# Will this change to a Trainium2 kernel pass its check?

The kernel runs 3 model parts in a row (sdxl, openelm, qwen317) on the 8 cores of one Trainium2 chip. It is written with Tile and Bass and kept as a source tree under src/, which a build step joins into one file. The check builds it, runs it in the instruction-level simulator with the race detector on, and compares the outputs with a reference. The source before the change passes.

## The change

~~~diff
--- a/src/common/warm.py
+++ b/src/common/warm.py
@@ -1,7 +1,7 @@
-def warm(s, n, stage):
+def warm(s, n, stage, use="spare"):
     ident = s.k.t["ident"]
     moving = ident[:, :].unsqueeze(1).broadcast_to([128, 4, 128])
-    bank = s.k.t.bank(stage, "spare")
+    bank = s.k.t.bank(stage, use)
     for _ in range(n):
         s.pe.eng.matmul(bank, ident[:, :], moving, start=True, stop=True)
 
--- a/src/openelm/attn.py
+++ b/src/openelm/attn.py
@@ -53,9 +53,9 @@
     with section(k, "openelm_attn") as s:
         for lane in (s.act, s.dve):
             s.early(lane, reads=(k.pair[0], k.pair[1]), writes=("ste", "e_P"))
-        warm(s, 8, "e_attn")
+        warm(s, 10, "e_attn")
         n = project(s, attend(s))
-        d, _ = norm_turn(s, t.bank("e_attn", "sums")[:, 0:384], n, t["e_hS"], "openelm_g_m", t.bank("e_attn", "small"), t.bank("e_attn", "rows_turned"))
+        d, _ = norm_turn(s, t.bank("e_attn", "sums")[:, 0:384], n, t["e_hS"], "openelm_g_m", t.bank("e_attn", "small"), t.bank("e_attn", "rows_turned"), "e_attn")
         s.ready(s.dve, d, t["e_hS"])
         s.finished(s.pe, *(t[x] for x in ("e_qT", "kvR", "ident", "identf", "pair4", "e_mask", "e_v", "e_P", "e_PT", "e_mT", "e_wo", "resid", "e_xn", "ste")), *k.pair)
         s.finished(s.act, *(t[x] for x in ("e_P", "ste", "e_PT", "e_mT", "e_xn", "epsc")), *k.pair)
--- a/src/openelm/hand_over.py
+++ b/src/openelm/hand_over.py
@@ -1,4 +1,5 @@
 from src.common.order import section
+from src.common.warm import warm
 from src.openelm import qkv
 from src.openelm.rows import intake
 from src.sdxl import ffn
@@ -18,6 +19,7 @@
         s.early(s.pe, reads=("e_wq", "e_wkv"))
         s.seal(s.act)
         n = qkv.project(s, intake(s))
+        warm(s, 10, "e_intake")
         qkv.turn(s, qkv.rotate(s, n))
         s.finished(s.pe, *(t[x] for x in ("ident", "pair4", "y0", "e_hT", "e_wq", "e_wkv", "e_rot", "e_xn", "ste")), *k.pair)
         s.finished(s.act, *(t[x] for x in ("e_xn", "ste", "epsc", "e_q5", "e_sq")), *k.pair)
--- a/src/qwen317/ffn.py
+++ b/src/qwen317/ffn.py
@@ -65,7 +65,7 @@
         s.early(s.act, reads=("vecs1",), writes=("q_hT", "q_sil"))
         s.early(s.dve, reads=("vecs1",), writes=("q_hT", "q_hn"))
         s.seal(s.act, s.dve)
-        warm(s, 9, "q_ffn")
+        warm(s, 12, "q_ffn")
         down(s, *up(s, gains(s)))
         s.finished(s.pe, t["q_hT"], t["q_wg"], t["q_wu"], t["q_hn"], t["q_hid"], t["q_wdn"], t["ident"])
         s.finished(s.act, t["q_hR"], t["q_hT"], t["vecs1"], t["q_sil"], t["epsc"], *k.pair)
--- a/src/qwen317/intake.py
+++ b/src/qwen317/intake.py
@@ -15,7 +15,7 @@
         pe.wait(dve, n)
         ps = t.bank("q_intake", "picked")
         n = pick(s, ps, t["y1"], [slice(32 * q, 32 * q + 32) for q in range(4)], PIECES)
-        v, m, _ = rms_turn(s, ps, n, t["q_xn"], t["ste"], t.bank("q_intake", "small"), t.bank("q_intake", "turned"), EPS)
+        v, m, _ = rms_turn(s, ps, n, t["q_xn"], t["ste"], t.bank("q_intake", "small"), t.bank("q_intake", "turned"), EPS, "q_intake")
         out = t["q_hS"][:].rearrange("p (j q) n -> p j q n", j=4)
         dve.wait(pe, m)
         for j in range(4):
--- a/src/qwen317/plan.py
+++ b/src/qwen317/plan.py
@@ -1,6 +1,6 @@
 from src.common.arena import F32, BF16
 BANKS = {
-    "q_intake": [("picked", (2,), ()), ("small", (3,), ()), ("turned", (4,), ())],
+    "q_intake": [("picked", (2,), ()), ("small", (3,), ()), ("turned", (4,), ()), ("spare", (5,), ())],
     "q_ffn": [("gated", (0, 1, 2, 3), ()), ("turned", (4, 5), ()), ("spare", (7,), ()), ("down", (6, 7, 0, 1), ("gated", "spare"))],
     "q_sum": [("sums", (2, 3), ()), ("spare", (4,), ())],
 }
--- a/src/sdxl/attn.py
+++ b/src/sdxl/attn.py
@@ -109,6 +109,7 @@
         heads.project(0, (1,))
         heads.project(0, (2,))
         heads.project(1, (0, 1, 2))
+        warm(s, 4, "attn", "idle")
         s.finished(s.pe, "qT", "kTo", "kTr", "qT2", "kTo2", "kTr2", "vo", "vr", "P", "PT", "ident", "mixS", "s_wo", "memT", "s_wckv")
         s.seal(s.act, s.dve)
         s.finished(s.act, "P", "PT", "mixS", "st2", "epsc", *k.pair)
--- a/src/sdxl/plan.py
+++ b/src/sdxl/plan.py
@@ -3,7 +3,7 @@
     "ln1": [("turned", (0, 1, 2), ()), ("vectors", (7,), ()), ("spare", (6,), ())],
     "qkv": [("spare", (6,), ()), ("k", (4, 5), ()), ("v", (7, 0), ()), ("q", (1, 2), ()), ("last", (3,), ()), ("mem", (4, 5), ("k",))],
     "attn": [("scores", (0, 1), ()), ("turned", (2, 3), ()), ("mixed", (4, 5, 4), ()), ("spare", (7,), ()), ("product", (6,), ()),
-             ("out0", (0, 1, 7), ("scores", "spare")), ("out1", (3, 5, 6), ("turned", "mixed", "product"))],
+             ("out0", (0, 1, 7), ("scores", "spare")), ("out1", (3, 5, 6), ("turned", "mixed", "product")), ("idle", (2,), ("turned",))],
     "rows": [("sums", (0, 1), ()), ("spread", (2, 3, 4, 5), ()), ("vectors", (7,), ()), ("small", (2,), ("spread",)),
              ("turned", (3, 2), ("spread", "small")), ("spare", (6,), ())],
     "cross": [("keys_turned", (7, 6), ()), ("queries", (4, 5, 7), ("keys_turned",)), ("scores", (0, 1, 2), ()),
~~~

## Review

The diff adds dummy matmuls through warm in several sections and passes a new last argument to norm_turn and rms_turn. Which files define and call warm, norm_turn and rms_turn, and where are bank and the bank tables handled?

~~~text
$ grep -rnE 'warm\(|norm_turn|rms_turn|def bank|BANKS|def finished|def early|def seal' src
src/sdxl/cross.py:16:    warm(s, 6, "cross")
src/sdxl/cross.py:86:    warm(s, 3, "cross")
src/sdxl/attn.py:89:        warm(s, 8, "attn")
src/sdxl/attn.py:94:                warm(s, 1 + u % 2, "attn")
src/sdxl/attn.py:102:        warm(s, 3, "attn")
src/sdxl/rows.py:18:            warm(s, 4, "rows")
src/sdxl/rows.py:24:    warm(s, 5, "rows")
src/sdxl/rows.py:54:        warm(s, 6, "rows")
src/sdxl/plan.py:2:BANKS = {
src/sdxl/ffn.py:38:        warm(s, 22, "ffn")
src/sdxl/ffn.py:57:    warm(s, 10, "sum")
src/sdxl/qkv.py:12:        warm(s, 2, "qkv")
src/sdxl/ln1.py:42:    warm(s, 22, "ln1")
src/qwen317/intake.py:3:from src.common.quarter import pick, rms_turn
src/qwen317/intake.py:18:        v, m, _ = rms_turn(s, ps, n, t["q_xn"], t["ste"], t.bank("q_intake", "small"), t.bank("q_intake", "turned"), EPS)
src/qwen317/plan.py:2:BANKS = {
src/qwen317/ffn.py:68:        warm(s, 9, "q_ffn")
src/qwen317/ffn.py:86:        warm(s, 8, "q_sum")
src/schedule.py:12:    for table in (s_plan.BANKS, e_plan.BANKS, q_plan.BANKS):
src/common/quarter.py:8:def rms_turn(s, ps, n, xn, st, small, bank, eps, stage=None):
src/common/quarter.py:12:    idle = (lambda n: warm(s, n, stage)) if stage else lambda n: None
src/common/warm.py:1:def warm(s, n, stage):
src/common/arena.py:19:    def banks(self, stage, use):
src/common/arena.py:21:    def bank(self, stage, use, i=0):
src/common/order.py:35:    def finished(self, lane, *tensors):
src/common/order.py:37:    def early(self, lane, reads=(), writes=()):
src/common/order.py:41:    def seal(self, *lanes):
src/common/fold.py:29:    warm(s, 5, stage)
src/common/fold.py:38:    put = beside() if beside else warm(s, 6, stage)
src/openelm/attn.py:6:from src.openelm.rows import norm_turn
src/openelm/attn.py:21:    warm(s, 3, "e_attn")
src/openelm/attn.py:34:        warm(s, 1, "e_attn")
src/openelm/attn.py:45:    warm(s, 1, "e_attn")
src/openelm/attn.py:56:        warm(s, 8, "e_attn")
src/openelm/attn.py:58:        d, _ = norm_turn(s, t.bank("e_attn", "sums")[:, 0:384], n, t["e_hS"], "openelm_g_m", t.bank("e_attn", "small"), t.bank("e_attn", "rows_turned"))
src/openelm/rows.py:3:from src.common.quarter import pick, rms_turn
src/openelm/rows.py:6:def norm_turn(s, ps, n, out, gain, small, bank, stage=None):
src/openelm/rows.py:8:    v, m, _ = rms_turn(s, ps, n, t["e_xn"], t["ste"], small, bank, EPS, stage)
src/openelm/rows.py:18:    return norm_turn(s, picked[:, 0:384], n, t["e_hT"], "openelm_g_a", t.bank("e_intake", "small"), t.bank("e_intake", "turned"),
src/openelm/plan.py:2:BANKS = {
(42 lines in all)
~~~

The grep places rms_turn at src/common/quarter.py line 8, with a stage argument that switches warm on at line 12, and norm_turn at src/openelm/rows.py line 6. Where inside rms_turn do the dummy matmuls run, and can they disturb the count that the caller waits on?

~~~text
$ cat -n src/common/quarter.py | sed -n '1,45p'
1	from src.common.arena import BF16
2	from src.common.kernel import Act, Alu
3	from src.common.warm import warm
4	def pick(s, ps, y, lanes, pieces):
5	    for q, a, lane, f, n in pieces:
6	        inst = s.pe.eng.matmul(ps[32 * q:32 * q + 32, a:a + n], s.k.t["ident"][:, lanes[lane]], y[:, f:f + n], start=True, stop=True)
7	    return s.pe.did(inst)
8	def rms_turn(s, ps, n, xn, st, small, bank, eps, stage=None):
9	    k, pe, act, dve = s.k, s.pe, s.act, s.dve
10	    width = ps.shape[-1]
11	    ss, r = st[:, 0:1], st[:, 1:2]
12	    idle = (lambda n: warm(s, n, stage)) if stage else lambda n: None
13	    act.wait(pe, n)
14	    idle(3)
15	    pe.wait(act, act.did(act.eng.activation(xn[:], ps, Act.Square, accum_out=ss)))
16	    act.wait(pe, pe.did(pe.eng.matmul(small[:, 0:1], k.t["pair4"][:, :], ss, start=True, stop=True)))
17	    idle(5)
18	    act.wait(act, act.did(act.eng.activation(r, small[:, 0:1], Act.Ln, scale=1.0 / (4 * width), bias=k.eps[eps])))
19	    dve.wait(act, act.did(act.eng.activation(r, r, Act.Exp, scale=-0.5)))
20	    m = dve.did(dve.eng.tensor_scalar(out=xn[:], in0=ps, scalar1=r, scalar2=None, op0=Alu.mult))
21	    pe.wait(dve, m)
22	    blocks = width // 128
23	    v = bank.bitcast(BF16)[:, 0:width].rearrange("p (j n) -> p j n", j=blocks)
24	    for j in range(blocks):
25	        inst = pe.eng.transpose(v[:, j, :], xn[:, j:width:blocks], k.t["ident"][:, :])
26	    turned = pe.did(inst)
27	    idle(3)
28	    return v, turned, m
~~~

The same grep shows the attention section of src/sdxl/attn.py, where the diff adds warm on the new idle bank after heads.project. Which matmuls, copies and waits use the turned bank and the out banks there?

~~~text
$ cat -n src/sdxl/attn.py | sed -n '1,80p'
1	from src.common.arena import BF16
2	from src.common.consts import make_pairs
3	from src.common.exchange import send_groups, sums_to_owners
4	from src.common.order import section
5	from src.common.softmax import divide, exponentials, minus_max
6	from src.common.warm import warm
7	from src.sdxl import cross_kv
8	from src.sdxl.config import SLOTS
9	class Heads:
10	    def __init__(self, s):
11	        self.s = s
12	        self.exp, self.norm, self.turned, self.put, self.mixes = {}, {}, {}, {}, {}
13	    def cols(self, u):
14	        st = self.s.k.t["st2"]
15	        return st[:, 3 * u:3 * u + 1], st[:, 3 * u + 1:3 * u + 2], st[:, 3 * u + 2:3 * u + 3]
16	    def scores(self, u):
17	        s, t = self.s, self.s.k.t
18	        hd, j = u // 2, u % 2
19	        i, rows, cols = hd // 2, slice(64 * (hd % 2), 64 * (hd % 2) + 64), slice(128 * j, 128 * j + 128)
20	        q, *keys = (t[x][:] for x in ("qT2", "kTo2", "kTr2")) if hd == 4 else (t[x][rows, i, :] for x in ("qT", "kTo", "kTr"))
21	        ps, (nmax, tot, _) = t.bank("attn", "scores", u % 2), self.cols(u)
22	        if u > 1:
23	            s.pe.wait(s.act, self.exp[u - 2])
24	        for half in range(2):
25	            inst = s.pe.eng.matmul(ps[:, 256 * half:256 * half + 256], q[:, cols], keys[half], start=True, stop=True)
26	        n = minus_max(s, s.pe.did(inst), ps, nmax)
27	        if u >= 4:
28	            s.act.wait(s.pe, self.turned[u - 4])
29	        self.exp[u] = exponentials(s, n, [ps], [t["P"][:, u % 4, :]], nmax, tot)
30	    def normalize(self, u):
31	        _, tot, inv = self.cols(u)
32	        self.norm[u] = divide(self.s, self.exp[u], [self.s.k.t["P"][:, u % 4, :]], tot, inv)
33	    def turn(self, u):
34	        s, t, hd, j = self.s, self.s.k.t, u // 2, u % 2
35	        pt = t.bank("attn", "turned", hd % 2).bitcast(BF16).rearrange("p (k n) -> p k n", k=4)
36	        s.pe.wait(s.dve, self.norm[u])
37	        if hd >= 2:
38	            s.pe.wait(*self.put[hd - 2])
39	        for kt in range(4):
40	            inst = s.pe.eng.transpose(pt[:, kt, 128 * j:128 * j + 128], t["P"][:, u % 4, 128 * kt:128 * kt + 128], t["ident"][:, :])
41	        self.turned[u] = s.pe.did(inst)
42	        if hd == 4:
43	            lane, cols = (s.act, s.dve)[j], slice(128 * j, 128 * j + 128)
44	            n = lane.take(s.pe, self.turned[u], t["PT"][:, 2, :, cols], pt[:, :, cols])
45	            if j:
46	                self.put[hd] = lane, n
47	            else:
48	                s.pe.wait(lane, n)
49	        elif j:
50	            lane = s.dve if hd % 2 else s.act
51	            if hd >= 2:
52	                lane.wait(s.pe, self.mixed)
53	            self.put[hd] = lane, lane.take(s.pe, self.turned[u], t["PT"][:, hd % 2], pt)
54	    def mix(self, i):
55	        s, t, m = self.s, self.s.k.t, SLOTS[i]
56	        heads = range(2 * i, 2 * i + m // 64)
57	        for hd in heads:
58	            s.pe.wait(*self.put[hd])
59	        mp = t.bank("attn", "mixed", i)[:, 0:256]
60	        for kt in range(4):
61	            v = (t["vo"], t["vr"])[kt // 2][:, kt % 2, :]
62	            for hd in heads:
63	                p = 64 * (hd % 2)
64	                inst = s.pe.eng.matmul(mp[p:p + 64, :], v[:, 64 * hd:64 * hd + 64], t["PT"][:, (0, 1, 0, 1, 2)[hd], kt, :], start=kt == 0, stop=kt == 3)
65	        self.mixed = s.pe.did(inst)
66	        order = lambda ap, axes: ap.rearrange(f"p ({axes}) -> p r m t", r=8, m=2)
67	        self.mixes[i] = s.act.take(s.pe, self.mixed, order(t["mixS"][0:m, i, :], "m r t"), order(mp[0:m, :], "r m t"))
68	    def project(self, m, slots):
69	        s, t, used = self.s, self.s.k.t, {}
70	        for n, ps in enumerate(t.banks("attn", f"out{m}")):
71	            a, width = 512 * n, min(512, 1280 - 512 * n)
72	            for i in slots:
73	                s.pe.wait(s.act, self.mixes[i])
74	                rows = SLOTS[i]
75	                inst = s.pe.eng.matmul(ps[:, 0:width], t["mixS"][0:rows, i, 128 * m:128 * m + 128], t["s_wo"][0:rows, i, a:a + width], start=i == 0, stop=i == 2)
76	            if slots[-1] == 2:
77	                lane = (s.dve, s.act)[(n + m) % 2]
78	                used[lane.name] = lane, lane.take(s.pe, s.pe.did(inst), t[f"opS{m}"][:, a:a + width], ps[:, 0:width])
79	        for lane, n in used.values():
80	            s.ready(lane, n, t[f"opS{m}"])
~~~

In rms_turn the warm calls sit at lines 14, 17 and 27, and each did at lines 15, 16 and 26 takes a named instruction; turn puts heads 0, 2 and 4 on turned index 0. In what order do mix, project and the new warm run in the section?

~~~text
$ cat -n src/sdxl/attn.py | sed -n '81,130p'
81	def run(k):
82	    with section(k, "attn") as s:
83	        for lane in (s.act, s.dve):
84	            s.early(lane, reads=(k.pair[0],), writes=("st2", "P"))
85	        make_pairs(s)
86	        heads, source = Heads(s), cross_kv.Products(s)
87	        heads.scores(0)
88	        heads.scores(1)
89	        warm(s, 8, "attn")
90	        heads.normalize(0)
91	        for u in range(2, 10):
92	            heads.scores(u)
93	            if u < 4:
94	                warm(s, 1 + u % 2, "attn")
95	            source.go((0, 0, 0, 0, 3, 3, 2, 3, 3, 2)[u])
96	            heads.normalize(u - 1)
97	            heads.turn(u - 2)
98	            if u == 6:
99	                heads.mix(0)
100	        heads.normalize(9)
101	        put = source.take()
102	        warm(s, 3, "attn")
103	        heads.turn(8)
104	        heads.mix(1)
105	        heads.turn(9)
106	        s.pe.wait(s.act, max(put, heads.exp[9]))
107	        heads.project(0, (0,))
108	        heads.mix(2)
109	        heads.project(0, (1,))
110	        heads.project(0, (2,))
111	        heads.project(1, (0, 1, 2))
112	        s.finished(s.pe, "qT", "kTo", "kTr", "qT2", "kTo2", "kTr2", "vo", "vr", "P", "PT", "ident", "mixS", "s_wo", "memT", "s_wckv")
113	        s.seal(s.act, s.dve)
114	        s.finished(s.act, "P", "PT", "mixS", "st2", "epsc", *k.pair)
115	        s.finished(s.dve, "P", "PT", "st2", *k.pair)
116	def exchange(k):
117	    t = k.t
118	    send_groups(k, [(sums_to_owners(t["opR"], [t["opS0"], t["opS1"]], 2), [t["opR"][:]]), cross_kv.sends(k)])
~~~

The grep puts bank and banks at src/common/arena.py lines 19 to 21. How does a bank table entry with a list of other uses become PSUM memory, and does a matmul to it need a claim on that memory?

~~~text
$ cat -n src/common/arena.py | sed -n '1,60p'
1	from concourse import mybir
2	F32, BF16 = mybir.dt.float32, mybir.dt.bfloat16
3	SLAB = 212480
4	SIZE = {F32: 4, BF16: 2}
5	class Arena:
6	    def __init__(self, nc, steps):
7	        self.nc, self.steps, self.regions, self.at, self.uses = nc, steps, [], {}, {}
8	        slab = nc.alloc_sbuf_tensor("arena", [128, SLAB // 4], F32)
9	        self.base = nc.lookup_mloc(slab).addr
10	        self.pair = [nc.alloc_psum_tensor(f"pair{i}", [128, 2, 512], F32) for i in range(4)]
11	    def plan_banks(self, table):
12	        for stage, uses in table.items():
13	            holder = {}
14	            for use, banks, leaving in uses:
15	                for q in banks:
16	                    assert holder.get(q, use) in (use, *leaving), f"{stage}: {use} takes bank {q} of {holder[q]}"
17	                    holder[q] = use
18	            self.uses[stage] = {use: banks for use, banks, _ in uses}
19	    def banks(self, stage, use):
20	        return [self.pair[q // 2][:, q % 2, :] for q in self.uses[stage][use]]
21	    def bank(self, stage, use, i=0):
22	        return self.banks(stage, use)[i]
23	    def pair_of(self, stage, use, i=0):
24	        a, b = self.uses[stage][use][2 * i:2 * i + 2]
25	        assert a % 2 == 0 and b == a + 1
26	        return self.pair[a // 2]
27	    def place(self, name, offset, shape, dtype, first, last):
28	        size = SIZE[dtype]
29	        for n in shape[1:]:
30	            size *= n
31	        a, b = self.steps.index(first), self.steps.index(last)
32	        assert a <= b and name not in self.at, f"{name}: {first} comes after {last}, or a name used twice"
33	        assert offset % 32 == 0 and offset + size <= SLAB, f"{name}: [{offset}, {offset + size}) does not fit"
34	        for other, lo, hi, c, d in self.regions:
35	            clash = offset < hi and lo < offset + size and a <= d and c <= b
36	            assert not clash, f"{name} and {other} share bytes while both are live"
37	        self.regions.append((name, offset, offset + size, a, b))
38	        self.at[name] = self.nc.alloc_sbuf_tensor_at(name, list(shape), dtype, offset=self.base + offset)
39	    def place_all(self, table):
40	        for row in table:
41	            self.place(*row)
42	    def __getitem__(self, name):
43	        return self.at[name]
~~~

The grep puts finished, early and seal at src/common/order.py lines 35 to 41, and the diff adds matmuls before finished in src/sdxl/attn.py. Which instruction does finished take as the end of a lane's work?

~~~text
$ cat -n src/common/order.py | sed -n '1,80p'
1	from contextlib import contextmanager
2	from concourse import mybir
3	class Lane:
4	    def __init__(self, name, eng, sem):
5	        self.name, self.eng, self.sem = name, eng, sem
6	        self.start()
7	    def start(self):
8	        self.n, self.seen = 0, {}
9	    def did(self, inst):
10	        inst.then_inc(self.sem, 1)
11	        self.n += 1
12	        return self.n
13	    def wait(self, lane, n=None):
14	        n = lane.n if n is None else n
15	        if self.seen.get(lane.name, 0) < n:
16	            self.eng.wait_ge(lane.sem, n)
17	            self.seen[lane.name] = n
18	    def copy(self, out, src, scale=None):
19	        if self.name == "act":
20	            return self.did(self.eng.copy(out, src) if scale is None else self.eng.activation(out, src, mybir.ActivationFunctionType.Copy, scale=scale))
21	        if scale is None:
22	            return self.did(self.eng.tensor_copy(out, src))
23	        return self.did(self.eng.tensor_scalar(out=out, in0=src, scalar1=scale, scalar2=None, op0=mybir.AluOpType.mult))
24	    def take(self, pe, n, out, src, scale=None):
25	        self.wait(pe, n)
26	        return self.copy(out, src, scale)
27	class Section:
28	    def __init__(self, k, done):
29	        self.k, self.done, self.last, self.sealed = k, done, [], []
30	        self.pe, self.act, self.dve, self.pool = (k.lanes[n] for n in ("pe", "act", "dve", "pool"))
31	        for lane in k.lanes.values():
32	            lane.start()
33	    def ready(self, lane, n, *tensors):
34	        self.done.setdefault((lane.sem, n), []).extend(t[:] for t in tensors)
35	    def finished(self, lane, *tensors):
36	        self.last.append((lane, [self.k.t[t] if isinstance(t, str) else t for t in tensors]))
37	    def early(self, lane, reads=(), writes=()):
38	        for nop, tensors in ((lane.eng.keepalive_nop, reads), (lane.eng.clobber_nop, writes)):
39	            if tensors:
40	                nop([lane.eng.lower_ap((self.k.t[t] if isinstance(t, str) else t)[:]) for t in tensors])
41	    def seal(self, *lanes):
42	        self.sealed += lanes
43	    def close(self):
44	        for lane in self.sealed:
45	            mark = self.k.t["seal_" + lane.name]
46	            lane.did(lane.eng.copy(mark[:], self.k.t["epsc"][0:1, 0:1]) if lane.name == "act" else lane.eng.memset(mark[:], 0.0))
47	            self.finished(lane, mark)
48	        for lane, tensors in self.last:
49	            self.ready(lane, lane.n, *tensors)
50	@contextmanager
51	def section(k, name):
52	    done = {}
53	    with k.tc.tile_critical(name=name, done=done):
54	        s = Section(k, done)
55	        yield s
56	        s.close()
~~~

Arena lines 11 to 18 check the table order and record the banks of each use; they issue no wait, so run time order of a shared bank has to be read elsewhere. Which banks do e_attn, e_intake and the other stages of src/openelm give to spare, and which lines of src/openelm use those banks?

~~~text
$ grep -rnE '"(e_[a-z]+|q_[a-z]+)": \[|\(\([0-9]|", \([0-9](, ?[0-9])*,?\), \(|bank\(|banks\(|pair_of\(|"e_intake"|"e_attn"' src/openelm
src/openelm/tables.py:20:    for kind, (g0, c) in enumerate(((0, 0), (32, 1), (32, 0), (0, 1))):
src/openelm/tables.py:21:        for i, (h0, n) in enumerate(((0, GROUP), (GROUP, 1))):
src/openelm/attn.py:11:    scores = [bank[:, 0:TOKENS] for bank in t.banks("e_attn", "scores")]
src/openelm/attn.py:16:    pv = t.bank("e_attn", "values").bitcast(BF16)[:, 0:384].rearrange("p (j a n) -> p j a n", j=3, a=2)
src/openelm/attn.py:21:    warm(s, 3, "e_attn")
src/openelm/attn.py:27:    pm = t.bank("e_attn", "mixed")[:, 0:192].rearrange("p (j a n) -> p j a n", j=3, a=2)
src/openelm/attn.py:30:        pt = t.bank("e_attn", "turned", j).bitcast(BF16)[:, 0:256].rearrange("p (a n) -> p a n", a=2)
src/openelm/attn.py:34:        warm(s, 1, "e_attn")
src/openelm/attn.py:43:    t, pe, p = s.k.t, s.pe, s.k.t.bank("e_attn", "sums")[:, 0:384]
src/openelm/attn.py:45:    warm(s, 1, "e_attn")
src/openelm/attn.py:56:        warm(s, 8, "e_attn")
src/openelm/attn.py:58:        d, _ = norm_turn(s, t.bank("e_attn", "sums")[:, 0:384], n, t["e_hS"], "openelm_g_m", t.bank("e_attn", "small"), t.bank("e_attn", "rows_turned"))
src/openelm/rows.py:16:    picked = t.bank("e_intake", "picked")
src/openelm/rows.py:18:    return norm_turn(s, picked[:, 0:384], n, t["e_hT"], "openelm_g_a", t.bank("e_intake", "small"), t.bank("e_intake", "turned"),
src/openelm/rows.py:19:                     "e_intake")[0]
src/openelm/plan.py:3:    "e_intake": [("picked", (0,), ()), ("small", (1,), ()), ("turned", (2,), ()), ("spare", (7,), ())],
src/openelm/plan.py:4:    "e_qkv": [("products", (4, 5), ()), ("kv_turned", (3,), ()), ("q_turned", (6,), ())],
src/openelm/plan.py:5:    "e_attn": [("scores", (0, 1, 2), ()), ("turned", (3, 4, 5), ()), ("values", (6,), ()), ("spare", (7,), ()), ("mixed", (6,), ("values",)),
src/openelm/plan.py:6:               ("sums", (0,), ("scores",)), ("small", (1,), ("scores",)), ("rows_turned", (2,), ("scores",))],
src/openelm/plan.py:7:    "e_ffn": [("spare", (7,), ()), ("ring", tuple(range(8)), ("spare",))],
src/openelm/plan.py:8:    "e_sum": [("sums", (0,), ()), ("spare", (4,), ())],
src/openelm/plan.py:13:    ("e_wo", 53248, [128, 6, 1536], BF16, "s_ag", "e_attn"),
src/openelm/plan.py:18:    ("e_mask", 209920, [128, 256], BF16, "s_ffn", "e_attn"),
src/openelm/plan.py:24:    ("kvR", 139776, [128, 8, 3, 32], BF16, "e_kv", "e_attn"),
src/openelm/plan.py:30:    ("e_xn", 177152, [128, 384], BF16, "e_in", "e_attn"),
src/openelm/plan.py:36:    ("e_qT", 184064, [64, 3, 128], BF16, "e_in", "e_attn"),
src/openelm/plan.py:37:    ("e_v", 184832, [128, 3, 2, 64], BF16, "e_attn", "e_attn"),
src/openelm/plan.py:38:    ("e_P", 185600, [128, 3, 256], BF16, "e_attn", "e_attn"),
src/openelm/plan.py:40:    ("e_PT", 187392, [128, 3, 2, 128], BF16, "e_attn", "e_attn"),
src/openelm/plan.py:41:    ("e_mT", 188928, [128, 6, 32], BF16, "e_attn", "e_attn"),
src/openelm/plan.py:42:    ("e_hS", 189440, [128, 12, 32], BF16, "e_attn", "e_ag"),
src/openelm/ffn.py:49:    p = t.bank("e_sum", "sums")[:, 0:384]
src/openelm/loads.py:5:    out = {"e_qkv": [(t["e_wq"], by_run(t["e_wq"][:]), runs(ins["openelm_w_q"], 4, 3))]}
src/openelm/qkv.py:7:    p = t.pair_of("e_qkv", "products")
src/openelm/qkv.py:21:    p, q5, tab, tmp, rot, sq = t.pair_of("e_qkv", "products"), t["e_q5"], t["e_tab"], t["e_tmp"], t["e_rot"], t["e_sq"]
src/openelm/qkv.py:33:    for kind, half in enumerate((0, 1, 1, 0)):
src/openelm/qkv.py:51:    ps = t.bank("e_qkv", "kv_turned").bitcast(BF16)
src/openelm/qkv.py:56:    pq = t.bank("e_qkv", "q_turned")[0:64].bitcast(BF16)[:, 0:384].rearrange("p (g n) -> p g n", g=4)
~~~

Section closing takes lane.n at lines 48 and 49 of src/common/order.py, and warm calls no did according to the diff. In src/qwen317/intake.py, which lanes release the PSUM pairs and ident, and what follows the trailing idle of rms_turn on the tensor engine?

~~~text
$ cat -n src/qwen317/intake.py | sed -n '1,40p'
1	from src.common.order import section
2	from src.common.outputs import own, to_rank_zero
3	from src.common.quarter import pick, rms_turn
4	from src.openelm import ffn
5	from src.qwen317.config import EPS
6	PIECES = [(0, 0, 0, 0, 384), (0, 384, 1, 0, 128), (1, 0, 1, 128, 256), (1, 256, 2, 0, 256),
7	          (2, 0, 2, 256, 128), (2, 128, 3, 0, 384), (3, 0, 0, 0, 384), (3, 384, 1, 0, 128)]
8	def run(k):
9	    t = k.t
10	    with section(k, "openelm_to_qwen") as s:
11	        pe, dve = s.pe, s.dve
12	        s.act.eng.preload_act_table_set("natural_log_exp_and_others")
13	        n = ffn.finish(s)
14	        s.ready(dve, n, t["y1"])
15	        pe.wait(dve, n)
16	        ps = t.bank("q_intake", "picked")
17	        n = pick(s, ps, t["y1"], [slice(32 * q, 32 * q + 32) for q in range(4)], PIECES)
18	        v, m, _ = rms_turn(s, ps, n, t["q_xn"], t["ste"], t.bank("q_intake", "small"), t.bank("q_intake", "turned"), EPS)
19	        out = t["q_hS"][:].rearrange("p (j q) n -> p j q n", j=4)
20	        dve.wait(pe, m)
21	        for j in range(4):
22	            n = dve.did(dve.eng.tensor_copy(out[:, j], v[:, j, 0:96].rearrange("p (q n) -> p q n", q=3)[:, :, 0:16]))
23	        s.ready(dve, n, t["q_hS"])
24	        dve.did(dve.eng.tensor_copy(t["resid"][:, 0:512], ps))
25	        s.finished(pe, *(t[x] for x in ("e_rsR", "identf", "ident", "permE", "pair4", "resid", "y1", "q_xn", "ste")), *k.pair[0:3])
26	        s.finished(s.act, *(t[x] for x in ("q_xn", "ste", "epsc")), *k.pair[0:3])
27	        s.finished(dve, *(t[x] for x in ("q_xn", "ste", "resid")), *k.pair[0:3])
28	def own_out(k):
29	    with section(k, "own_y1") as s:
30	        own(s, k.t["y1R"], k.t["y1"])
31	        s.finished(s.pool, "y1R", "y1")
32	def send_out(k):
33	    t = k.t
34	    to_rank_zero(k, "outputs", [(t["y0R"], t["y0"]), (t["y1R"], t["y1"])])
35	def store_out(k):
36	    t = k.t
37	    out = k.outs[1].rearrange("(h r v) (q f) -> q h v r f", h=2, r=8, q=4)
38	    for q in range(4):
39	        for h in range(2):
40	            rows = slice(32 * q + 16 * h, 32 * q + 16 * h + 16)
~~~

The tables give spare bank 7 in e_attn and e_intake, where no other use of those stages or e_qkv takes it; q_intake gets bank 5. The trailing warms of q_intake, e_attn and attn follow the tensor engine's last did. Which sections of src/sdxl name a pair, and which lanes touch a pair in an early call?

~~~text
$ grep -rnE 'early\(|section\(k|k\.pair|"ident"|t\.pair|memset|step\(|warm\(s|\("attn|attn\.|hand_over\.|rows\.run|cross\.|intake\.' src/sdxl
src/sdxl/cross_kv.py:10:        inst = s.pe.eng.transpose(ps[:, i, :], t["mem"][:, first:128 * RUN * (g + 1):RUN], t["ident"][:, :])
src/sdxl/cross_kv.py:15:        self.ps = s.k.t.bank("attn", "product")[:, 0:2 * CKV]
src/sdxl/cross.py:14:            inst = pe.eng.transpose(view[:, i, :], ck[:, 128 * (a + i):128 * (a + i) + 128], t["ident"][:, :])
src/sdxl/cross.py:16:    warm(s, 6, "cross")
src/sdxl/cross.py:55:            inst = s.pe.eng.transpose(pt[:, b, :], t["cP"][:, b0 + b, :], t["ident"][:, :])
src/sdxl/cross.py:83:    start_from(s, t.pair_of("cross", "next"), t["resid"], t["identf"], t["rows6"][:, 1, :])
src/sdxl/cross.py:86:    warm(s, 3, "cross")
src/sdxl/attn.py:21:        ps, (nmax, tot, _) = t.bank("attn", "scores", u % 2), self.cols(u)
src/sdxl/attn.py:35:        pt = t.bank("attn", "turned", hd % 2).bitcast(BF16).rearrange("p (k n) -> p k n", k=4)
src/sdxl/attn.py:40:            inst = s.pe.eng.transpose(pt[:, kt, 128 * j:128 * j + 128], t["P"][:, u % 4, 128 * kt:128 * kt + 128], t["ident"][:, :])
src/sdxl/attn.py:59:        mp = t.bank("attn", "mixed", i)[:, 0:256]
src/sdxl/attn.py:70:        for n, ps in enumerate(t.banks("attn", f"out{m}")):
src/sdxl/attn.py:82:    with section(k, "attn") as s:
src/sdxl/attn.py:84:            s.early(lane, reads=(k.pair[0],), writes=("st2", "P"))
src/sdxl/attn.py:89:        warm(s, 8, "attn")
src/sdxl/attn.py:94:                warm(s, 1 + u % 2, "attn")
src/sdxl/attn.py:102:        warm(s, 3, "attn")
src/sdxl/attn.py:112:        s.finished(s.pe, "qT", "kTo", "kTr", "qT2", "kTo2", "kTr2", "vo", "vr", "P", "PT", "ident", "mixS", "s_wo", "memT", "s_wckv")
src/sdxl/attn.py:114:        s.finished(s.act, "P", "PT", "mixS", "st2", "epsc", *k.pair)
src/sdxl/attn.py:115:        s.finished(s.dve, "P", "PT", "st2", *k.pair)
src/sdxl/rows.py:16:        pair, lane = t.pair_of("rows", "spread", i % 2), (s.dve, s.act)[i % 2]
src/sdxl/rows.py:18:            warm(s, 4, "rows")
src/sdxl/rows.py:24:    warm(s, 5, "rows")
src/sdxl/rows.py:40:    with section(k, "rows") as s:
src/sdxl/rows.py:41:        sums = t.pair_of("rows", "sums")
src/sdxl/rows.py:42:        start_from(s, sums, t["xr"], t["ident"], t["rows6"][:, 0, :])
src/sdxl/rows.py:45:        n, kept = norm(s, sums, n, 0, t["c_xn"], t["h2T"], beside=lambda: cross.turn_keys(s, copied))
src/sdxl/rows.py:46:        mixed = cross.attend(s, n, kept)
src/sdxl/rows.py:47:        sums = t.pair_of("cross", "next")
src/sdxl/rows.py:54:        warm(s, 6, "rows")
src/sdxl/rows.py:55:        s.finished(s.pe, "opR", "permS", "xr", "rows6", "lanes2", "resid", "identf", "ident", "pair2", "h2T", "s_wco", "ckR", "cqT", "ckT",
src/sdxl/rows.py:56:                   "cvR", "cP", "cPT", "cmT", "c_xn", "f_xn", "stl", "vstage1", *k.pair)
src/sdxl/rows.py:58:        s.finished(s.act, "stl", "epsc", "stc", "cP", "cPT", "cmT", "ckT", "h2T", "cqT", "norm4", *k.pair)
src/sdxl/rows.py:60:                   "c_xn", "f_xn", *k.pair)
src/sdxl/ffn.py:36:    with section(k, "sdxl_ffn") as s:
src/sdxl/ffn.py:38:        warm(s, 22, "ffn")
src/sdxl/ffn.py:46:        s.finished(s.pe, "ident", "h3Ra", "h3Rb", "s_wg", "s_wu", "s_wdn", "hid")
src/sdxl/ffn.py:47:        s.finished(s.act, "gel", "vecs1", *k.pair)
src/sdxl/ffn.py:48:        s.finished(s.dve, "gel", "hid", "vecs1", *k.pair)
src/sdxl/ffn.py:55:    t, p = s.k.t, s.k.t.pair_of("sum", "sums")
(49 lines in all)
~~~

The first grep showed src/schedule.py planning the bank tables at line 12. In which order do the steps around the attention and hand over sections run?

~~~text
$ grep -rnE . src/schedule.py
1:from src.common import consts, setup
2:from src.common.order import section
3:from src.common.stream import Stream
4:from src.openelm import attn as e_attn, ffn as e_ffn, hand_over, loads as e_loads, plan as e_plan, qkv as e_qkv, tables
5:from src.qwen317 import ffn as q_ffn, intake as q_intake, loads as q_loads, plan as q_plan
6:from src.sdxl import attn, ffn, loads as s_loads, plan as s_plan, qkv, rows
7:STEPS = ["setup", "s_self", "s_ckv", "s_mix", "s_oproj", "s_cq", "s_rows", "s_ag", "s_ffn", "s_rs", "e_in", "e_kv", "e_attn", "e_ag", "e_ffn", "e_rs",
8:         "q_in", "q_ag", "q_ffn", "q_rs", "q_sum", "end"]
9:def plan(k):
10:    for table in (consts.REGIONS, s_plan.REGIONS, e_plan.REGIONS, q_plan.REGIONS):
11:        k.t.place_all(table)
12:    for table in (s_plan.BANKS, e_plan.BANKS, q_plan.BANKS):
13:        k.t.plan_banks(table)
14:    return Stream(k, s_loads.loads(k) | e_loads.loads(k) | q_loads.loads(k))
15:def run(k):
16:    stream = plan(k)
17:    with k.tc.manual_schedule():
18:        stream.go("x", "qkv")
19:        stream.go("ckv", "wo", "wcq")
20:        setup.load_first(k)
21:        with section(k, "constants") as s:
22:            consts.make(s)
23:        qkv.run(k)
24:        qkv.exchange(k)
25:        setup.load(k)
26:        attn.run(k)
27:        attn.exchange(k)
28:        stream.go("wco", "gate", "up", hold=["opR", "ckR", "cvR"])
29:        rows.run(k)
30:        ffn.gather(k)
31:        setup.burst(k, "small_tables", k.pool, tables.small_loads(k))
32:        stream.go("down", "e_qkv", "e_wo", hold=["h3Ra", "h3Rb"])
33:        ffn.run(k)
34:        ffn.exchange(k)
35:        hand_over.finish(k)
36:        stream.go("e_up", hold=["rsR"])
37:        with e_qkv.exchange(k):
38:            hand_over.run(k)
39:        stream.go("q_gate0", "q_gate1", hold=["kvR"])
40:        e_attn.run(k)
(55 lines in all)
~~~

The schedule runs rows after attn, and src/sdxl/rows.py has no early call. Which sections under src name a PSUM pair in early or finished, and how long does the constants table keep ident, which the trailing warms read after the last did?

~~~text
$ grep -rnE 'early\(|k\.pair|memset|"ident", [0-9]|iota|SLOTS =|section\(k' src
src/sdxl/config.py:4:SLOTS = (128, 128, 64)
src/sdxl/attn.py:82:    with section(k, "attn") as s:
src/sdxl/attn.py:84:            s.early(lane, reads=(k.pair[0],), writes=("st2", "P"))
src/sdxl/attn.py:114:        s.finished(s.act, "P", "PT", "mixS", "st2", "epsc", *k.pair)
src/sdxl/attn.py:115:        s.finished(s.dve, "P", "PT", "st2", *k.pair)
src/sdxl/rows.py:40:    with section(k, "rows") as s:
src/sdxl/rows.py:56:                   "cvR", "cP", "cPT", "cmT", "c_xn", "f_xn", "stl", "vstage1", *k.pair)
src/sdxl/rows.py:58:        s.finished(s.act, "stl", "epsc", "stc", "cP", "cPT", "cmT", "ckT", "h2T", "cqT", "norm4", *k.pair)
src/sdxl/rows.py:60:                   "c_xn", "f_xn", *k.pair)
src/sdxl/ffn.py:36:    with section(k, "sdxl_ffn") as s:
src/sdxl/ffn.py:47:        s.finished(s.act, "gel", "vecs1", *k.pair)
src/sdxl/ffn.py:48:        s.finished(s.dve, "gel", "hid", "vecs1", *k.pair)
src/sdxl/qkv.py:9:    with section(k, "qkv") as s:
src/sdxl/qkv.py:44:            s.ready(lane, lane.n, k.pair[0], k.pair[1], k.pair[3])
src/sdxl/qkv.py:48:        s.finished(act, "hT", "st1", "vecs0", "epsc", "memT", k.pair[2])
src/sdxl/qkv.py:49:        s.finished(dve, "hT", "st1", "vecs0", "x0", "x1", "xn0", "xn1", k.pair[2])
src/qwen317/intake.py:10:    with section(k, "openelm_to_qwen") as s:
src/qwen317/intake.py:25:        s.finished(pe, *(t[x] for x in ("e_rsR", "identf", "ident", "permE", "pair4", "resid", "y1", "q_xn", "ste")), *k.pair[0:3])
src/qwen317/intake.py:26:        s.finished(s.act, *(t[x] for x in ("q_xn", "ste", "epsc")), *k.pair[0:3])
src/qwen317/intake.py:27:        s.finished(dve, *(t[x] for x in ("q_xn", "ste", "resid")), *k.pair[0:3])
src/qwen317/intake.py:29:    with section(k, "own_y1") as s:
src/qwen317/ffn.py:62:    with section(k, "qwen_ffn") as s:
src/qwen317/ffn.py:64:        s.early(s.pe, reads=("q_wg", "q_wu"), writes=(k.pair[0], k.pair[1]))
src/qwen317/ffn.py:65:        s.early(s.act, reads=("vecs1",), writes=("q_hT", "q_sil"))
src/qwen317/ffn.py:66:        s.early(s.dve, reads=("vecs1",), writes=("q_hT", "q_hn"))
src/qwen317/ffn.py:71:        s.finished(s.act, t["q_hR"], t["q_hT"], t["vecs1"], t["q_sil"], t["epsc"], *k.pair)
src/qwen317/ffn.py:72:        s.finished(s.dve, t["q_hR"], t["q_hT"], t["vecs1"], t["q_sil"], t["q_hn"], t["q_hid"], *k.pair)
src/qwen317/ffn.py:79:    with section(k, "qwen_sum") as s:
src/qwen317/ffn.py:82:            s.early(lane, reads=(k.pair[1],), writes=("y2",))
src/qwen317/ffn.py:95:        s.finished(pe, k.pair[2], t["pickQ"], t["resid"], t["ident"], t["q_rsR"])
src/qwen317/ffn.py:96:        s.finished(act, t["y2"], k.pair[1])
src/qwen317/ffn.py:97:        s.finished(dve, t["y2"], k.pair[1])
src/schedule.py:21:        with section(k, "constants") as s:
src/common/outputs.py:5:        s.pool.did(s.pool.eng.memset(buffer[:], 0.0))
src/common/banks.py:10:        return q, self.s.k.pair[q // 2][:, q % 2, :]
src/common/order.py:37:    def early(self, lane, reads=(), writes=()):
src/common/order.py:46:            lane.did(lane.eng.copy(mark[:], self.k.t["epsc"][0:1, 0:1]) if lane.name == "act" else lane.eng.memset(mark[:], 0.0))
src/common/order.py:51:def section(k, name):
src/common/consts.py:14:    ("ident", 130048, [128, 128], BF16, "setup", "end"),
src/common/consts.py:35:        dve.did(dve.eng.memset(s.k.eps[e], e))
(61 lines in all)
~~~

The printed part shows ident placed from setup to end and SLOTS as 128, 128, 64, but the list left out the openelm lines. Which openelm sections name pairs in early or finished?

~~~text
$ grep -rnE 'early\(|k\.pair|section\(k|pe\.(wait|did|eng)|Ring|Banks|def |warm\(|\.take\(' src/openelm
src/openelm/tables.py:5:def small_loads(k):
src/openelm/tables.py:16:def make(s):
src/openelm/attn.py:7:def attend(s):
src/openelm/attn.py:14:        pe.eng.matmul(ps, t["e_qT"][:, j, :], t["kvR"][0:64, :, j, :], start=True, stop=False)
src/openelm/attn.py:15:        scored.append(pe.did(pe.eng.matmul(ps, t["ident"][:, :], t["e_mask"][:, :], start=False, stop=True)))
src/openelm/attn.py:19:            inst = pe.eng.transpose(pv[32 * (r % 4):32 * (r % 4) + 32, j, r // 4, :], t["kvR"][64:128, r, j, :], t["ident"][64:128, 64:128])
src/openelm/attn.py:20:    turned = pe.did(inst)
src/openelm/attn.py:21:    warm(s, 3, "e_attn")
src/openelm/attn.py:26:    v = dve.take(pe, turned, t["e_v"][:], pv)
src/openelm/attn.py:29:        pe.wait(dve, divide(s, exps[j], [t["e_P"][:, j, :]], col(tot, j), col(inv, j)))
src/openelm/attn.py:32:            inst = pe.eng.transpose(pt[:, kt, :], t["e_P"][:, j, 128 * kt:128 * kt + 128], t["ident"][:, :])
src/openelm/attn.py:33:        put = s.act.take(pe, pe.did(inst), t["e_PT"][:, j], pt)
src/openelm/attn.py:34:        warm(s, 1, "e_attn")
src/openelm/attn.py:35:        pe.wait(s.act, put)
src/openelm/attn.py:36:        pe.wait(dve, v)
src/openelm/attn.py:40:                inst = pe.eng.matmul(pm[64 * pp:64 * pp + 64, j], t["e_v"][:, j, kt, :], rhs, start=kt == 0, stop=kt == 1)
src/openelm/attn.py:41:    return s.act.take(pe, pe.did(inst), t["e_mT"][:], pm.rearrange("p j a n -> p (j a) n"))
src/openelm/attn.py:42:def project(s, a):
src/openelm/attn.py:44:    pe.eng.matmul(p, t["identf"][:, :], t["resid"][:, 0:384], start=True, stop=False)
src/openelm/attn.py:45:    warm(s, 1, "e_attn")
src/openelm/attn.py:46:    pe.wait(s.act, a)
src/openelm/attn.py:49:            inst = pe.eng.matmul(p[32 * q:32 * q + 32, :], t["e_mT"][:, i, :], t["e_wo"][:, i, 384 * q:384 * q + 384], start=False, stop=i == 5)
src/openelm/attn.py:50:    return pe.did(inst)
src/openelm/attn.py:51:def run(k):
src/openelm/attn.py:53:    with section(k, "openelm_attn") as s:
src/openelm/attn.py:55:            s.early(lane, reads=(k.pair[0], k.pair[1]), writes=("ste", "e_P"))
src/openelm/attn.py:56:        warm(s, 8, "e_attn")
src/openelm/attn.py:60:        s.finished(s.pe, *(t[x] for x in ("e_qT", "kvR", "ident", "identf", "pair4", "e_mask", "e_v", "e_P", "e_PT", "e_mT", "e_wo", "resid", "e_xn", "ste")), *k.pair)
src/openelm/attn.py:61:        s.finished(s.act, *(t[x] for x in ("e_P", "ste", "e_PT", "e_mT", "e_xn", "epsc")), *k.pair)
src/openelm/attn.py:62:        s.finished(s.dve, *(t[x] for x in ("e_v", "e_P", "e_xn", "ste", "vecs1", "resid")), *k.pair)
src/openelm/rows.py:6:def norm_turn(s, ps, n, out, gain, small, bank, stage=None):
src/openelm/rows.py:13:def intake(s):
src/openelm/hand_over.py:5:def finish(k):
src/openelm/hand_over.py:7:    with section(k, "sdxl_sum") as s:
src/openelm/hand_over.py:10:        s.finished(s.pe, k.pair[2], t["ident"], t["rsR"], t["identf"], t["permS"], t["resid"], t["lanes2"], t["row_down"])
src/openelm/hand_over.py:11:        s.finished(s.act, t["y0"], k.pair[3])
src/openelm/hand_over.py:12:        s.finished(s.dve, t["y0"], k.pair[3])
src/openelm/hand_over.py:13:def run(k):
src/openelm/hand_over.py:15:    with section(k, "sdxl_to_openelm") as s:
src/openelm/hand_over.py:16:        s.early(s.act, writes=("e_xn", "ste", "e_q5", "e_sq"))
(77 lines in all)
~~~

Lines 60 to 62 of src/openelm/attn.py show that e_attn finishes all pairs for three lanes; by the bank table its new warms stay on bank 7. The list was cut and showed no line of src/openelm/qkv.py or src/openelm/ffn.py. Does the check confirm that the added matmuls stay harmless?

## Verdict

1. The change adds dummy matmuls that read ident and write spare banks and, in attn, the new idle bank. By the diff, warm calls no did, so no semaphore count moves; rms_turn (quarter.py 15, 16, 26) still marks its own instructions.
2. attn, bank 2: the table check (arena.py 14-17) accepts idle after turned, since out1 takes 3, 5, 6. Head 4 is the last in bank 2. Its act copy is waited for at attn.py 48, its dve copy at 57-58 through mix(2), where SLOTS[2] = 64 gives head 4. Project 0 and 1 do not use bank 2. Closed.
3. q_intake, bank 5: picked 2, small 3, turned 4 and e_sum banks 0 and 4 leave it free, and intake.py 25-27 releases pair[0:3], which contains it. Closed within the stage; fold.py and the earlier release by e_ffn were not read.
4. e_attn and e_intake use bank 7, which no use of e_attn, e_intake or e_qkv shares. Closed. The q_ffn change alters a count on bank 7, which down takes later on.
5. Heaviest risk: trailing matmuls run after the last did, so a release may precede them. ident lives from setup to end (consts.py 14). The next bank writes are likely on the same tensor engine, in order; qwen_ffn's early pair writes (ffn.py 64) are on pe. src/openelm/ffn.py remains unread, so this stays open but likely harmless.

Forecast: passes.

## The check

~~~text
tile_stack_sdxl_openelm_qwen317.py: 41 modules, 1666 lines
Relative error of output 0 in the simulator: 4.892e-03
Relative error of output 1 in the simulator: 6.229e-03
Relative error of output 2 in the simulator: 7.330e-03
1 passed
~~~

## What the pass rests on

The check passed with relative errors of 4.892e-03, 6.229e-03 and 7.330e-03, so the added matmuls raised no error in this check. Safety in attn rests on bank 2, which project leaves alone. If idle lies instead on bank 6, whose last product ACT copies with no tensor engine wait after it, does the race detector object?

The choice of bank 2 for idle keeps the four trailing matmuls away from out1, which holds banks 3, 5 and 6. In project(1), index n = 2 with m = 1 selects act at src/sdxl/attn.py line 77, and line 78 lets act copy bank 6 into opS1. No line between it and the new warm makes the tensor engine wait for that copy. With idle on bank 6, the dummy matmuls overwrite the product while act may still read it, so the kernel should fail with a data race.

~~~diff
--- a/src/sdxl/plan.py
+++ b/src/sdxl/plan.py
@@ -3,7 +3,7 @@
     "ln1": [("turned", (0, 1, 2), ()), ("vectors", (7,), ()), ("spare", (6,), ())],
     "qkv": [("spare", (6,), ()), ("k", (4, 5), ()), ("v", (7, 0), ()), ("q", (1, 2), ()), ("last", (3,), ()), ("mem", (4, 5), ("k",))],
     "attn": [("scores", (0, 1), ()), ("turned", (2, 3), ()), ("mixed", (4, 5, 4), ()), ("spare", (7,), ()), ("product", (6,), ()),
-             ("out0", (0, 1, 7), ("scores", "spare")), ("out1", (3, 5, 6), ("turned", "mixed", "product")), ("idle", (2,), ("turned",))],
+             ("out0", (0, 1, 7), ("scores", "spare")), ("out1", (3, 5, 6), ("turned", "mixed", "product")), ("idle", (6,), ("out1",))],
     "rows": [("sums", (0, 1), ()), ("spread", (2, 3, 4, 5), ()), ("vectors", (7,), ()), ("small", (2,), ("spread",)),
              ("turned", (3, 2), ("spread", "small")), ("spare", (6,), ())],
     "cross": [("keys_turned", (7, 6), ()), ("queries", (4, 5, 7), ("keys_turned",)), ("scores", (0, 1, 2), ()),
~~~

The build should accept the table, and the simulator should stop with PsumBankConflict inside WorkerRaceCondition between a tensor engine matmul on bank 6 and the act copy of that bank into opS1 in the attn section.

~~~text
tile_stack_sdxl_openelm_qwen317.py: 41 modules, 1666 lines
E   concourse.bass_interp.WorkerRaceCondition: Worker process crashed during simulation: 1 (exit code 1), 2 (exit code 1), 3 (exit code 1), 4 (exit code 1), 5 (exit code 1), 6 (exit code 1), 7 (exit code 1), 8 (exit code 1)
E   Worker 1 raised bass_rust.PsumBankConflict: PSUM bank conflict (core 0): Activation READ(pair3) and the earlier PE WRITE(pair3) both use PSUM bank 6, partitions 0-31, and nothing orders them: the earlier instruction is PE instruction #273 and engine Activation is only synchronized with PE instructions through #272. Two engines may not access one 2048-byte PSUM bank within the same 32-partition quadrant at the same time, reads included and whether or not their bytes overlap (here partitions 0-127 on PE and 0-127 on Activation): the bank is one single-ported RAM per partition and the hardware does not arbitrate. On trn2 the NEFF runs to completion and NRT reports TRAINIUM_NC_ERROR_TYPE_PSUM_COLLISION (NRT_EXEC_COMPLETED_WITH_ERR, code 1004), a colliding read can return corrupted data and a colliding Activation or DVE write is mostly dropped; measured for every pairing of a PE write, an Activation read or write and a DVE read or write in one block, clean across quadrants and across banks. Order the two with a semaphore wait, or put them on different banks. (neuron-cc's scheduler fen
E   Prior Instruction I-2356 :  PE Matmult out=[dt.float32@pair3_set:[[1024, 128], [1, 512]]] in=[dt.bfloat16@timed_kernel/ident_96_set:[[128, 128], [0, 4], [1, 128]], dt.bfloat16@timed_kernel/ident_96_set:[[128, 128], [1, 128]]] start_tensor_calc=True stop_tensor_calc=True tile_size=(128, 128) tile_position=(0, 0)  layer=timed_kernel
E   Current Instruction I-2355 : ACT TensorCopy wait:S[lane_pe]>=46 out=[dt.bfloat16@timed_kernel/opS1_114_set+1024:[[1280, 128], [1, 256]]] in=[dt.float32@pair3_set:[[1024, 128], [1, 256]]]  update:S[lane_act]++1 layer=timed_kernel
E   Prior WRITE AP: PhysicalAccessPattern(ap=[[1024, 128], [1, 512]], offset=0, dtype=dt.float32, dynamic_ap_info=None, memref='pair3', memsetref='pair3_set', shape_register=None, bass_ap=None)
E   Current READ AP: PhysicalAccessPattern(ap=[[1024, 128], [1, 256]], offset=0, dtype=dt.float32, dynamic_ap_info=None, memref='pair3', memsetref='pair3_set', shape_register=None, bass_ap=None)
E   Prior Instruction Traceback:
E     File "test_sim_stack_sdxl_openelm_qwen317.py", line 1161, in test_tile_stack_sdxl_openelm_qwen317
E       _rtest()
E     File "test_sim_stack_sdxl_openelm_qwen317.py", line 867, in test_tile_stack_sdxl_openelm_qwen317
E       _ret = tile_stack_sdxl_openelm_qwen317_kernel(tc, ins, outs)
E     File "src/main.py:13, in tile_stack_sdxl_openelm_qwen317_kernel
E       schedule__run(common_kernel__Kernel(tc, ins, outs, schedule__STEPS))
E     File "src/schedule.py:26, in schedule__run
E       sdxl_attn__run(k)
E     File "src/sdxl/attn.py:112, in sdxl_attn__run
E       common_warm__warm(s, 4, "attn", "idle")
E     File "src/common/warm.py:6, in common_warm__warm
E       s.pe.eng.matmul(bank, ident[:, :], moving, start=True, stop=True)
E   Current Instruction Traceback:
E     File "test_sim_stack_sdxl_openelm_qwen317.py", line 1161, in test_tile_stack_sdxl_openelm_qwen317
E       _rtest()
E     File "test_sim_stack_sdxl_openelm_qwen317.py", line 867, in test_tile_stack_sdxl_openelm_qwen317
E       _ret = tile_stack_sdxl_openelm_qwen317_kernel(tc, ins, outs)
E     File "src/main.py:13, in tile_stack_sdxl_openelm_qwen317_kernel
E       schedule__run(common_kernel__Kernel(tc, ins, outs, schedule__STEPS))
E     File "src/schedule.py:26, in schedule__run
E       sdxl_attn__run(k)
E     File "src/sdxl/attn.py:111, in sdxl_attn__run
E       heads.project(1, (0, 1, 2))
E     File "src/sdxl/attn.py:78, in project
E       used[lane.name] = lane, lane.take(s.pe, s.pe.did(inst), t[f"opS{m}"][:, a:a + width], ps[:, 0:width])
E     File "src/common/order.py:26, in take
E       return self.copy(out, src, scale)
E     File "src/common/order.py:20, in copy
E       return self.did(self.eng.copy(out, src) if scale is None else self.eng.activation(out, src, common_order__mybir.ActivationFunctionType.Copy, scale=scale))
E   (The other workers' errors are in this exception's `raised`, and on stderr.)
1 failed
~~~

## Why

In attn, the added matmuls write idle on bank 2, which out0 and out1 in src/sdxl/plan.py do not list. Before them, head 4 is the last to use bank 2: src/sdxl/attn.py line 48 makes PE wait for its ACT copy, and line 58, through mix(2), for its DVE copy. That kernel passed. With idle on bank 6, line 78 lets ACT copy that bank into opS1, and no PE wait for this copy stands before the warm; this run failed with PsumBankConflict inside WorkerRaceCondition. The runs do not isolate the waits at lines 48 and 58, nor the warms of the other sections.

To carry away: in attn, PE writes to a bank that another engine had been given to copy from held where a PE wait covered that copy, and failed on bank 6, where nothing ordered the two.

Read before the verdict: src/common/quarter.py:1-45, src/sdxl/attn.py:1-80, src/sdxl/attn.py:81-130, src/common/arena.py:1-60, src/common/order.py:1-80, src/qwen317/intake.py:1-40.
